# Will this change to a Trainium2 kernel pass its check?

The kernel runs 3 model parts in a row (whispd, granmoe, helium) on the 8 cores of one Trainium2 chip. It is written with Tile and Bass and kept as a source tree under src/, which a build step joins into one file. The check builds it, runs it in the instruction-level simulator with the race detector on, and compares the outputs with a reference. The source before the change passes.

## The change

~~~diff
--- a/src/granmoe/experts.py
+++ b/src/granmoe/experts.py
@@ -51,13 +51,12 @@
     wait(k, k.pe, ("moe.hid_t", e + 1))
     if e == 0:
         residual(k)
-    for n in (0, 1):
-        for c in range(4):
-            if n == 0:
-                need(k, k.pe, index, f"wd{e}.{c}")
+    for c in range(4):
+        need(k, k.pe, index, f"wd{e}.{c}")
+        for n in (0, 1):
             last = chain(k.pe, k.ps[n][:, :], [(t.hidden_t[:, e % 2, c, :], getattr(t, f"wd{e}")[:, c, 512 * n : 512 * n + 512])])
-        if e == EXPERTS - 1:
-            last.then_inc(k.sem("moe.y"), 1)
+            if e == EXPERTS - 1 and c == 3:
+                last.then_inc(k.sem("moe.y"), 1)
 def emit(k, index):
     products(k, 0, ORDERS[0][:4], index)
     tokens.sums(k)
--- a/src/helium/attend.py
+++ b/src/helium/attend.py
@@ -11,7 +11,7 @@
     wait(k, k.pe, ("hel.dve", 5), ("hel.act", 4))
     chain(k.pe, k.ps[3][0:PAIRS, 0:B], [(flat(t.q_rot), t.k_new[:])], opens=True).then_inc(k.sem("hel.s"), 1)
     for b in range(B):
-        last = chain(k.pe, k.ps[2][:, b:PAIRS:32], [(t.keys_t[:, b, 0:E], t.q_rot[:, :, b])], opens=b == 0)
+        last = chain(k.pe, k.ps[2][:, b:PAIRS:32], [(t.keys_t[:, b, :], t.q_rot[:, :, b])], opens=b == 0)
     last.then_inc(k.sem("hel.pe"), 1)
     wait(k, k.dve, ("hel.s", 1))
     k.dve.scalar_tensor_tensor(out=t.newest[:], in0=k.ps[3][0:PAIRS, 0:B], scalar=1.0, in1=t.batch[:], op0=MUL, op1=MUL, accum_out=t.s_new[:]).then_inc(h, 1)
--- a/src/helium/cache.py
+++ b/src/helium/cache.py
@@ -31,5 +31,6 @@
     engine = k.act if n == 1 else k.dve
     wait(k, engine, ("cache.turned", n + 1), ("mlp.down", 2))
     copy = engine.copy if n == 1 else engine.tensor_copy
-    copy(out=t.keys_t[:, GROUP * n : GROUP * n + GROUP, 0:E], in_=bank[:, :].rearrange("e (b s) -> e b s", b=GROUP)).then_inc(k.sem("cache.copied" if n == 1 else "cache.copied_dve"), 1)
+    out = t.keys_t[:].rearrange("e b s -> e (b s)").rearrange("e (p i) -> e i p", i=24)[:, GROUP * n : GROUP * n + GROUP, :]
+    copy(out=out, in_=bank[:, :].rearrange("e (i p) -> e i p", i=GROUP)).then_inc(k.sem("cache.copied" if n == 1 else "cache.copied_dve"), 1)
 
--- a/src/helium/loads.py
+++ b/src/helium/loads.py
@@ -9,9 +9,10 @@
         rows += [(out[odd:128:2, :], src) for odd in (0, 1)]
     return rows
 def caches(k):
-    out = []
-    for name in ("k", "v"):
-        src, dst = k.ins[f"helium_{name}_past"].rearrange("b o s e -> s (b o) e"), getattr(k.t, name + "_cache")
+    t, out = k.t, []
+    for name, pattern in (("k", "b o s e -> (b o s) e"), ("v", "b o s e -> s (b o) e")):
+        src, dst = k.ins[f"helium_{name}_past"].rearrange(pattern), getattr(t, name + "_cache")
+        src = src.rearrange("(p i) e -> p i e", i=24) if name == "k" else src
         out += [Load(f"{name}_cache.{n}", dst[:, 8 * n : 8 * n + 8, :], src[:, 8 * n : 8 * n + 8, :], READ_OUT) for n in range(3)]
     return out
 def weights(k):
--- a/src/helium/plan.py
+++ b/src/helium/plan.py
@@ -9,7 +9,7 @@
     ("k_cache", [128, 24, 128], BF16),
     ("v_cache", [128, 24, 128], BF16),
     ("woh", [128, 16, 256], BF16),
-    ("keys_t", [128, 24, 130], BF16),
+    ("keys_t", [128, 24, 128], BF16),
     ("q_rot", [128, 2, 32], BF16),
     ("x2_in", [24, 1024], BF16),
     ("x2", [24, 1024], BF16),
--- a/src/pace.py
+++ b/src/pace.py
@@ -1,7 +1,7 @@
 from src.common.stream import RING
 STEPS = (
     ("wco.0", 6, ()),
-    ("wup.2", 8, (("kv.vals", 6),)),
+    ("wup.4", 8, (("kv.vals", 6),)),
     ("wd0.0", 8, (("cross.mix_t", 1),)),
     ("wd1.0", 8, (("mlp.part", 2),)),
     ("wd1.2", 8, (("hand.act", 1), ("hand.dve", 1))),
--- a/src/schedule.py
+++ b/src/schedule.py
@@ -90,8 +90,8 @@
         cross_kv.values_copied(k, i)
         if i == 2:
             out_proj.seed_x(k, index)
-        if i % 2:
-            cross_kv.piece(k, i // 2)
+        if i != 2:
+            cross_kv.piece(k, max(i - 2, 0))
         if i == 3:
             cross_q.seed(k)
             norms.other_gains(k)
@@ -155,7 +155,7 @@
     output.emit(k, index)
 def settle_whispd(k):
     within = exchange.WITHIN
-    exchange.left(k, k.pool, ("heads", within), *((f"kv.in{n}", 2 * exchange.ACROSS) for n in range(len(cross_kv.PIECES))), ("heads2", within), ("slices", within))
+    exchange.left(k, k.pool, ("heads", within), *((f"kv.in{n}", count) for n, count in enumerate(cross_kv.ARRIVED)), ("heads2", within), ("slices", within))
     exchange.left_by_some(k, "y0t", 2 * within, handover.READERS)
     exchange.left_by_some(k, "y0", 8, handover.READERS)
     exchange.left_by_some(k, "y0_rest", 8, handover.OTHERS)
--- a/src/whispd/cross_attn.py
+++ b/src/whispd/cross_attn.py
@@ -5,7 +5,7 @@
 from src.common.order import wait
 from src.common.transpose import turn
 from src.whispd.config import E, HEADS, ROWS, SCALE, TILES, WIDE
-from src.whispd.cross_kv import values
+from src.whispd.cross_kv import ARRIVED, values
 ROUNDS = 3
 ORDER = tuple((h, j) for h in range(HEADS) for j in range(ROUNDS))
 RING = 2
@@ -15,8 +15,8 @@
     bank = k.ps[2 + n % RING]
     if n < ORDER.index((0, j)) + 1:
         wait(k, k.pe, *(((("cq.act", 2), ("kv.keys", 8), ("consts.below", 12)), (("kv.keys", 12),), ())[j]))
-        for piece in ((), (0,), (1, 2))[j]:
-            exchange.landed(k, k.pe, f"kv.in{piece}", 2 * exchange.ACROSS)
+        if j:
+            exchange.landed(k, k.pe, f"kv.in{j - 1}", ARRIVED[j - 1])
     if n >= RING:
         wait(k, k.pe, ("cross.max", n - RING + 1))
     chain(k.pe, bank[0:ROWS, :].rearrange("q (i r) -> q i r", i=4), [(t.queries_c[:, h, :], t.keys_c[:, 4 * j : 4 * j + 4, h, :])], opens=True).then_inc(k.sem("cross.s"), 1)
--- a/src/whispd/cross_kv.py
+++ b/src/whispd/cross_kv.py
@@ -7,7 +7,8 @@
 from src.whispd.config import E, HEADS, WIDE
 from src.whispd.qkv import pair_and_third
 OWN = 6
-PIECES = ((0, 2), (2, 4), (4, 6))
+PIECES = ((0, 2, 0), (2, 4, 1), (4, 5, 1), (5, 6, 1))
+ARRIVED = [2 * exchange.ACROSS * sum(n == m for _, _, m in PIECES) for n in (0, 1)]
 KEYS = (6, 0, 6, 5, 6, 5)
 VALUES = (0, 2, 3, 2, 3, 2)
 def values(t, i):
@@ -44,10 +45,10 @@
     by_head = k.ps[VALUES[i]][:, 0:192].rearrange("r (h e) -> r h e", h=HEADS)
     k.act.copy(out=values(k.t, i)[:, :, 0:E], in_=by_head).then_inc(k.sem("kv.vals"), 1)
 def piece(k, n):
-    t, (lo, hi) = k.t, PIECES[n]
+    t, (lo, hi, count) = k.t, PIECES[n]
     wait(k, k.pool, ("kv.keys", 2 * hi), ("kv.vals", hi))
     flat = lambda ap: ap.rearrange("p i h e -> p (i h e)")
-    exchange.across_halves(k, f"kv.in{n}", [
+    exchange.across_halves(k, f"kv.in{count}", [
         (flat(t.keys_c[0:E, OWN + lo : OWN + hi]), flat(t.keys_c[0:E, lo:hi])),
         tuple(t.values_c[:, a + lo : a + hi].rearrange("p i w -> p (i w)") for a in (OWN, 0)),
     ])
--- a/src/whispd/mlp.py
+++ b/src/whispd/mlp.py
@@ -5,7 +5,7 @@
 from src.common.prenorm import ORDER, ready
 from src.common.stream import need
 from src.whispd.config import B_DOWN, B_UP, ROWS
-from src.whispd.cross_kv import PIECES
+from src.whispd.cross_kv import ARRIVED
 from src.whispd.out_proj import HALVES
 def seed(k):
     t = k.t
@@ -26,7 +26,7 @@
             last = chain(k.pe, _hidden(k, m), [(t.wup[:, c, 128 * m : 128 * m + 128], t.h_t[:, c, 0:96])])
         if m % 3 == 2:
             last.then_inc(k.sem("mlp.up"), 1)
-    exchange.left(k, k.act, *((f"kv.in{n}", 2 * exchange.ACROSS) for n in range(len(PIECES))))
+    exchange.left(k, k.act, *((f"kv.in{n}", count) for n, count in enumerate(ARRIVED)))
     for i in range(2):
         wait(k, k.act, ("mlp.up", i + 1))
         k.act.activation(out=t.hid_t[:, 3 * i : 3 * i + 3, :], in_=k.ps[4 + i][:, 0:288].rearrange("f (m q) -> f m q", m=3), func=FN.Gelu_apprx_tanh).then_inc(k.sem("mlp.act"), 1)
~~~

## Review

The diff splits the whispd key and value exchange into four pieces counted on two semaphores and turns the helium key cache load into a new row order. What do src/whispd/cross_kv.py's surrounding lines show about who writes keys_c and values_c, and which waits stand before each piece?

~~~text
$ cat -n src/whispd/cross_kv.py | sed -n '1,60p'
1	from src.common import exchange
2	from src.common.matmul import chain
3	from src.common.order import wait
4	from src.common.stream import need
5	from src.common.transpose import turn
6	from src.whispd import biases
7	from src.whispd.config import E, HEADS, WIDE
8	from src.whispd.qkv import pair_and_third
9	OWN = 6
10	PIECES = ((0, 2), (2, 4), (4, 6))
11	KEYS = (6, 0, 6, 5, 6, 5)
12	VALUES = (0, 2, 3, 2, 3, 2)
13	def values(t, i):
14	    return t.values_c[:, i, 0 : HEADS * WIDE].rearrange("p (h e) -> p h e", h=HEADS)
15	def turned(k, i, index):
16	    t = k.t
17	    need(k, k.pe, index, f"mem.{(0, 1, 1, 3, 3, 3)[i]}")
18	    wait(k, k.pe, ("kv.mem_t", i))
19	    turn(k.pe, [(k.pb[7][:, c * 128 : c * 128 + 128], t.mem[:, i, c:768:6]) for c in range(6)], t.ident).then_inc(k.sem("kv.turned"), 1)
20	def lifted(k, i):
21	    t = k.t
22	    wait(k, k.act, ("kv.turned", i + 1), ("kv.pv", max(i - 1, 0)))
23	    k.act.copy(out=t.mem_t[:, i % 2], in_=k.pb[7][:, 0:768].rearrange("p (c r) -> p c r", c=6)).then_inc(k.sem("kv.mem_t"), 1)
24	def product_keys(k, i, index):
25	    t, ps, mem_t = k.t, k.ps[KEYS[i]], k.t.mem_t[:, i % 2]
26	    if i == 0:
27	        need(k, k.pe, index, "wck.0")
28	        wait(k, k.pe, ("bias.dve", 2))
29	    wait(k, k.pe, ("kv.keys", max(2 * i - 2, 0)), ("kv.mem_t", i + 1))
30	    for n, (out, cols) in enumerate(pair_and_third(ps, 128)):
31	        last = chain(k.pe, out, [(t.wck[:, c, cols], mem_t[:, c, :]) for c in range(6)], opens=n == 0)
32	    last.then_inc(k.sem("kv.pk"), 1)
33	def product_values(k, i, index):
34	    t, mem_t = k.t, k.t.mem_t[:, i % 2]
35	    if i == 0:
36	        need(k, k.pe, index, "wcv.0")
37	    wait(k, k.pe, ("kv.vals", max(i - 1, 0)), ("kv.mem_t", i + 1))
38	    chain(k.pe, k.ps[VALUES[i]][:, 0:192], [(mem_t[:, c, :], t.wcv[:, c, :]) for c in range(6)], opens=True).then_inc(k.sem("kv.pv"), 1)
39	def keys_copied(k, i):
40	    wait(k, k.dve, ("kv.pk", i + 1), ("bias.dve", 2))
41	    biases.keys_out(k, k.t.keys_c[0:E, i], k.ps[KEYS[i]], 0, 128, k.sem("kv.keys"))
42	def values_copied(k, i):
43	    wait(k, k.act, ("kv.pv", i + 1))
44	    by_head = k.ps[VALUES[i]][:, 0:192].rearrange("r (h e) -> r h e", h=HEADS)
45	    k.act.copy(out=values(k.t, i)[:, :, 0:E], in_=by_head).then_inc(k.sem("kv.vals"), 1)
46	def piece(k, n):
47	    t, (lo, hi) = k.t, PIECES[n]
48	    wait(k, k.pool, ("kv.keys", 2 * hi), ("kv.vals", hi))
49	    flat = lambda ap: ap.rearrange("p i h e -> p (i h e)")
50	    exchange.across_halves(k, f"kv.in{n}", [
51	        (flat(t.keys_c[0:E, OWN + lo : OWN + hi]), flat(t.keys_c[0:E, lo:hi])),
52	        tuple(t.values_c[:, a + lo : a + hi].rearrange("p i w -> p (i w)") for a in (OWN, 0)),
53	    ])
~~~

Lines 46-53 show piece waits for kv.keys 2*hi and kv.vals hi on k.pool, then sends through exchange.across_halves. Which i values reach the changed schedule.py call max(i - 2, 0), and what stands around it?

~~~text
$ cat -n src/schedule.py | sed -n '44,122p'
44	    wait(k, k.pe, ("consts.pool", 1), ("consts.dve", 2))
45	    warm.spin(k, 30, bank=3)
46	    norms.statistics(k, index)
47	    norms.normalize(k)
48	    cross_kv.turned(k, 0, index)
49	    cross_kv.lifted(k, 0)
50	    norms.first_gains(k)
51	    qkv.seed(k)
52	    biases.keys(k)
53	    warm.spin(k, 7, bank=1)
54	    norms.turn_in(k)
55	    cross_kv.product_keys(k, 0, index)
56	    cross_kv.keys_copied(k, 0)
57	    consts.below_keys(k, 3, 6)
58	    cross_kv.product_values(k, 0, index)
59	    cross_kv.values_copied(k, 0)
60	    qkv.queries(k, index)
61	    qkv.keys(k, index)
62	    qkv.values(k, index)
63	    self_attn.scores(k)
64	    self_attn.maxima(k)
65	    cross_kv.turned(k, 1, index)
66	    cross_kv.lifted(k, 1)
67	    consts.below_keys(k, 6, 12)
68	    warm.spin(k, 6, bank=0)
69	    self_attn.rows(k)
70	    biases.values(k)
71	    self_attn.shift(k)
72	    warm.spin(k, 5, bank=0)
73	    self_attn.mix(k)
74	    cross_kv.product_keys(k, 1, index)
75	    warm.spin(k, 8, bank=3)
76	    self_attn.turned(k)
77	    cross_kv.keys_copied(k, 1)
78	    out_proj.gather(k, "heads", t.mix_t, t.mix_all, ("self.dve", 7))
79	    source_tiles(k, index)
80	    out_proj.project(k, "heads", index, "wo", t.mix_all)
81	def source_tiles(k, index):
82	    for i in range(1, 6):
83	        if i < 5:
84	            cross_kv.turned(k, i + 1, index)
85	            cross_kv.lifted(k, i + 1)
86	        if i > 1:
87	            cross_kv.product_keys(k, i, index)
88	            cross_kv.keys_copied(k, i)
89	        cross_kv.product_values(k, i, index)
90	        cross_kv.values_copied(k, i)
91	        if i == 2:
92	            out_proj.seed_x(k, index)
93	        if i % 2:
94	            cross_kv.piece(k, i // 2)
95	        if i == 3:
96	            cross_q.seed(k)
97	            norms.other_gains(k)
98	def cross_attention(k, index):
99	    t = k.t
100	    wait(k, k.pe, ("kv.keys", 12))
101	    warm.spin(k, 24, bank=6)
102	    norms.before_cross(k)
103	    cross_q.emit(k, index)
104	    warm.spin(k, 8, bank=6)
105	    cross_attn.emit(k, lambda: out_proj.seed_bias(k))
106	    cross_attn.finish(k)
107	    out_proj.gather(k, "heads2", t.mix_t2, t.mix_all2, ("cross.mix_t", 1))
108	    warm.spin(k, 34, bank=3)
109	    mlp.seed(k)
110	    granmoe_tokens.gain(k)
111	    consts.emit_folds(k)
112	    cache.rotation(k)
113	    out_proj.project(k, "heads2", index, "wco", t.mix_all2)
114	def feed_forward(k, index):
115	    warm.spin(k, NORM, bank=3)
116	    norms.before_mlp(k)
117	    tables.gelu(k)
118	    mlp.up(k, index)
119	    mlp.quarter(k)
120	    tables.logs(k)
121	    mlp.down(k, index)
122	    handover.scatter(k)
~~~

Lines 82-94 show i running from 1 to 5, so pieces 0, 1, 2, 3 go out at i = 1, 3, 4, 5 in order. Who calls exchange.across_halves, landed and left on kv.in across src/?

~~~text
$ grep -rnE 'across_halves|def landed|def left|ACROSS\b|kv\.in|PIECES|keys_t\b|k_cache|"?cache\.(turned|copied)|wup\.[0-9]|READ_OUT|HELIUM_CACHE' src
src/pace.py:4:    ("wup.2", 8, (("kv.vals", 6),)),
src/schedule.py:158:    exchange.left(k, k.pool, ("heads", within), *((f"kv.in{n}", 2 * exchange.ACROSS) for n in range(len(cross_kv.PIECES))), ("heads2", within), ("slices", within))
src/common/exchange.py:5:ACROSS = 16
src/common/exchange.py:17:def across_halves(k, name, moves):
src/common/exchange.py:30:def landed(k, engine, name, count=LANDED):
src/common/exchange.py:32:def left(k, engine, *sends):
src/common/exchange.py:42:def left_by_some(k, name, count, ranks):
src/whispd/cross_attn.py:19:            exchange.landed(k, k.pe, f"kv.in{piece}", 2 * exchange.ACROSS)
src/whispd/cross_kv.py:10:PIECES = ((0, 2), (2, 4), (4, 6))
src/whispd/cross_kv.py:47:    t, (lo, hi) = k.t, PIECES[n]
src/whispd/cross_kv.py:50:    exchange.across_halves(k, f"kv.in{n}", [
src/whispd/mlp.py:8:from src.whispd.cross_kv import PIECES
src/whispd/mlp.py:29:    exchange.left(k, k.act, *((f"kv.in{n}", 2 * exchange.ACROSS) for n in range(len(PIECES))))
src/helium/plan.py:9:    ("k_cache", [128, 24, 128], BF16),
src/helium/plan.py:12:    ("keys_t", [128, 24, 130], BF16),
src/helium/cache.py:29:    need(k, k.pe, index, f"k_cache.{n}")
src/helium/cache.py:30:    turn(k.pe, [(bank[:, E * i : E * i + E], t.k_cache[:, GROUP * n + i, :]) for i in range(GROUP)], t.ident).then_inc(k.sem("cache.turned"), 1)
src/helium/cache.py:32:    wait(k, engine, ("cache.turned", n + 1), ("mlp.down", 2))
src/helium/cache.py:34:    copy(out=t.keys_t[:, GROUP * n : GROUP * n + GROUP, 0:E], in_=bank[:, :].rearrange("e (b s) -> e b s", b=GROUP)).then_inc(k.sem("cache.copied" if n == 1 else "cache.copied_dve"), 1)
src/helium/loads.py:2:READ_OUT = (("heads.pe", 2),)
src/helium/loads.py:3:READ_OUT2 = (("cq.pe", 1), ("heads2.pe", 2))
src/helium/loads.py:15:        out += [Load(f"{name}_cache.{n}", dst[:, 8 * n : 8 * n + 8, :], src[:, 8 * n : 8 * n + 8, :], READ_OUT) for n in range(3)]
src/helium/loads.py:26:            out.append(Load(f"w{name}_h.{i}", dst[:, h, c : c + n, :], src[:, h, c : c + n, :], READ_OUT))
src/helium/loads.py:28:    after, src = (*READ_OUT2, ("x2t", 16)), k.ins["helium_w_o"].rearrange("(j p) n -> p j n", p=128)
src/helium/attend.py:14:        last = chain(k.pe, k.ps[2][:, b:PAIRS:32], [(t.keys_t[:, b, 0:E], t.q_rot[:, :, b])], opens=b == 0)
src/helium/qkv.py:25:    wait(k, pe, ("cache.copied_dve", 1))
src/helium/qkv.py:37:    wait(k, pe, ("hel.dve", 3), ("rot.dve", 8), ("cache.copied_dve", 2), ("cache.copied", 1))
~~~

The diff's lines use across_halves, landed and left of src/common/exchange.py. What do the lines of that file show on counts?

~~~text
$ cat -n src/common/exchange.py | sed -n '1,80p'
1	from src.common import routes
2	LANDED = 16
3	EACH = 8
4	WITHIN = 4 * EACH
5	ACROSS = 16
6	ROOT = 0
7	def meet(k):
8	    k.pool.remote_sem_update_broadcast(k.sem("meet"), k.sem("meet.left"), replica_group_size=8)
9	def gather(k, name, out, src, pattern, **sizes):
10	    return k.pool.remote_dma_broadcast_einops(out, src, k.sem(name), k.sem(name + ".left"), repeat=pattern, sizes=sizes or None)
11	def scatter(k, name, out, src, pattern, **sizes):
12	    return k.pool.remote_dma_broadcast_einops(out, src, k.sem(name), k.sem(name + ".left"), rearrange=pattern, sizes=sizes or None)
13	def within_half(k, name, out_src):
14	    for arm, rank in routes.arms(k):
15	        for to in routes.by_distance(rank, range(routes.half(rank), 8, 2)):
16	            routes.send(k, arm, to, routes.engines(rank, to), *out_src(routes.group(rank), routes.group(to)), name)
17	def across_halves(k, name, moves):
18	    for arm, rank in routes.arms(k):
19	        for out, src in moves:
20	            routes.send(k, arm, rank ^ 1, routes.ALL, out, src, name)
21	def to_all(k, name, out_src_of_rank):
22	    for arm, rank in routes.arms(k):
23	        if move := out_src_of_rank(rank):
24	            for to in routes.by_distance(rank, range(8)):
25	                routes.send(k, arm, to, routes.engines(rank, to), *move, name)
26	def to_root(k, name, out_src_of_rank):
27	    for arm, rank in routes.arms(k):
28	        if move := out_src_of_rank(rank):
29	            routes.send(k, arm, ROOT, routes.engines(rank, ROOT), *move, name)
30	def landed(k, engine, name, count=LANDED):
31	    engine.wait_ge(k.sem(name), count)
32	def left(k, engine, *sends):
33	    for name, count in sends:
34	        engine.wait_ge(k.sem(name + ".left"), count)
35	def at_root(k, *arrivals):
36	    for _, rank in routes.arms(k):
37	        if rank == ROOT:
38	            for name, count in arrivals:
39	                landed(k, k.pool, name, count)
40	def out(k, name):
41	    k.pool.nop().then_inc(k.sem(f"out.{name}"), 1)
42	def left_by_some(k, name, count, ranks):
43	    for _, rank in routes.arms(k):
44	        if rank in ranks:
45	            left(k, k.pool, (name, count))
46	def blank_elsewhere(k, *tensors):
47	    for _, rank in routes.arms(k):
48	        for i, tensor in enumerate(tensors if rank != ROOT else ()):
49	            k.pool.wait_ge(k.sem("blank"), i)
50	            k.pool.memset(tensor[:], 0.0).then_inc(k.sem("blank"), 1)
51	            k.pool.wait_ge(k.sem("blank"), i + 1)
~~~

Lines 17-20 send each move with one send; line 31 waits for at least a count. Hazards: arena overlap from the smaller keys_t and the earlier wup.2, interleaved keys_t writes, moe.y, kv.in counts. Where do src/ lines name keys_t, wup, STEPS, moe.y and the placing of plans?

~~~text
$ grep -rnE 'keys_t\b|"?wup|STEPS|moe\.y"|PLAN|plan\b|arena|opens=|q_rot|residual\(|GROUP\b|keys_c' src
src/main.py:2:from src.common import arena
src/main.py:3:from src.common import plan as shared
src/main.py:6:from src.granmoe import plan as granmoe_plan
src/main.py:8:from src.helium import plan as helium_plan
src/main.py:10:from src.whispd import plan as whispd_plan
src/main.py:15:    slab, banks = arena.slab(nc)
src/main.py:17:        k = Context(tc, ins, psum, shared.PLACES + whispd_plan.PLACES + granmoe_plan.PLACES + helium_plan.PLACES)
src/main.py:18:        with_y0 = {name for name, *_ in whispd_plan.PLACES}
src/pace.py:2:STEPS = (
src/pace.py:4:    ("wup.2", 8, (("kv.vals", 6),)),
src/pace.py:11:    steps, ahead, even = {name: (n, after) for name, n, after in STEPS}, loads[0].ahead, RING
src/schedule.py:56:    cross_kv.keys_copied(k, 0)
src/schedule.py:77:    cross_kv.keys_copied(k, 1)
src/schedule.py:88:            cross_kv.keys_copied(k, i)
src/schedule.py:153:    output.residual(k)
src/common/consts.py:28:    k.dve.memset(k.t.keys_c[64:128, lo:hi], 1.0).then_inc(k.sem("consts.below"), hi - lo)
src/common/plan.py:1:from src.common.arena import lay
src/common/matmul.py:1:def chain(pe, out, pairs, opens=False):
src/common/matmul.py:6:def row(pe, out, ones, bias, opens=False):
src/common/context.py:2:from src.common import arena
src/common/context.py:8:        self.t = arena.place(nc, placings)
src/common/context.py:9:        self.ps, self.pb = arena.banks(psum)
src/common/prenorm.py:55:def residual(k, name, tile, gain, bias, bank, out):
src/whispd/cross_attn.py:22:    chain(k.pe, bank[0:ROWS, :].rearrange("q (i r) -> q i r", i=4), [(t.queries_c[:, h, :], t.keys_c[:, 4 * j : 4 * j + 4, h, :])], opens=True).then_inc(k.sem("cross.s"), 1)
src/whispd/cross_attn.py:43:        last = k.pe.matmul(bank[:, i * 96 : i * 96 + 96], lhsT=t.keys_c[:, 4 * j + i, h, :], rhs=t.queries_c[:, h, :], start=i == 0, stop=True, skip_group_check=True)
src/whispd/cross_attn.py:55:        last = chain(k.pe, _mixed(k, h), [(t.probs_c[:, h, i, :], values(t, i)[:, h, :])], opens=h in (0, HEADS - 1) and i == 0)
src/whispd/cross_q.py:11:        row(k.pe, out, k.t.rows[0:1, B_CQ + cols.start : B_CQ + cols.stop], k.t.ones[0:1, 0:96], opens=i == 0)
src/whispd/cross_kv.py:31:        last = chain(k.pe, out, [(t.wck[:, c, cols], mem_t[:, c, :]) for c in range(6)], opens=n == 0)
src/whispd/cross_kv.py:38:    chain(k.pe, k.ps[VALUES[i]][:, 0:192], [(mem_t[:, c, :], t.wcv[:, c, :]) for c in range(6)], opens=True).then_inc(k.sem("kv.pv"), 1)
src/whispd/cross_kv.py:39:def keys_copied(k, i):
src/whispd/cross_kv.py:41:    biases.keys_out(k, k.t.keys_c[0:E, i], k.ps[KEYS[i]], 0, 128, k.sem("kv.keys"))
src/whispd/cross_kv.py:51:        (flat(t.keys_c[0:E, OWN + lo : OWN + hi]), flat(t.keys_c[0:E, lo:hi])),
src/whispd/handover.py:28:        last = chain(k.pe, k.ps[2][:, OWN * s : OWN * s + OWN], [(t.slices[:, first : first + 127 * step + 1 : step], t.fold24[:])], opens=s == 0)
src/whispd/handover.py:36:        chain(k.pe, k.ps[bank][0:OWN, 0 : hi - lo], [(t.fold24[:], t.slices[:, lo:hi])], opens=True).then_inc(k.sem("hand.pe"), 1)
src/whispd/mlp.py:13:        row(k.pe, _hidden(k, m), t.rows[0:1, B_UP + 128 * m : B_UP + 128 * m + 128], t.ones[0:1, 0:96], opens=m % 3 == 0)
src/whispd/mlp.py:15:        row(k.pe, k.ps[6 + bank][0:ROWS, 0 : hi - lo], t.quarter[0:1, 0:96], t.rows[0:1, B_DOWN + lo : B_DOWN + hi], opens=True)
src/whispd/mlp.py:21:        need(k, k.pe, index, f"wup.{i}")
src/whispd/mlp.py:26:            last = chain(k.pe, _hidden(k, m), [(t.wup[:, c, 128 * m : 128 * m + 128], t.h_t[:, c, 0:96])])
src/whispd/biases.py:10:            last = row(k.pe, bank[at : at + E, column : column + 1], t.rows[0:1, first + h * E : first + h * E + E], t.ones[0:1, 0:1], opens=column < 2)
src/whispd/biases.py:20:        last = row(k.pe, bank[:, 192 * n : 192 * n + 192], t.ones[0:1, 0:128], t.rows[0:1, first : first + 192], opens=n == 0)
(92 lines in all)
~~~

The output was capped at 40 of 92 lines, so keys_t and moe.y rest open; it does show src/main.py 15-18 and src/common/context.py 8 placing every plan through arena. How does arena lay bytes, so what do keys_t's 96 fewer bytes per partition move?

~~~text
$ cat -n src/common/arena.py | sed -n '1,60p'
1	import math
2	from types import SimpleNamespace
3	from concourse import mybir
4	from src.common.kinds import BF16, F32, width
5	FIRST, END = 16512, 229344
6	REGIONS = {}
7	_at = 0
8	for _name, _size in (("stream", 59904), ("experts", 98304), ("consts", 11904), ("state", 42720)):
9	    REGIONS[_name] = (_at, _size)
10	    _at += _size
11	assert FIRST + _at <= END, FIRST + _at
12	def lay(region, start, rows):
13	    out, at = [], start
14	    for name, shape, dtype in rows:
15	        size = math.prod(shape[1:]) * width(dtype)
16	        out.append((name, shape, dtype, region, at))
17	        at += -(-size // 32) * 32
18	    assert at <= REGIONS[region][1], (region, start, at)
19	    return out, at
20	def place(nc, placings):
21	    t = SimpleNamespace()
22	    for name, shape, dtype, region, at in placings:
23	        tensor = nc.alloc_sbuf_tensor_at(name, list(shape), dtype, offset=FIRST + REGIONS[region][0] + at)
24	        setattr(t, name, tensor)
25	    return t
26	def banks(psum):
27	    wide = psum[:, :].bitcast(BF16)
28	    f32 = [psum[:, 512 * b : 512 * (b + 1)] for b in range(8)]
29	    b16 = [wide[:, 1024 * b : 1024 * (b + 1)] for b in range(8)]
30	    return f32, b16
31	def slab(nc):
32	    return (
33	        nc.sbuf_tensor("slab", [128, END - FIRST], mybir.dt.uint8),
34	        nc.psum_tensor("banks", [128, 8 * 512], F32),
35	    )
~~~

The diff shrinks keys_t in src/helium/plan.py, whose tiles src/main.py line 17 hands to the placing. Where in that plan does keys_t stand, which tiles come after it, and is there a start address?

~~~text
$ cat -n src/helium/plan.py | sed -n '1,60p'
1	from src.common.arena import lay
2	from src.common.kinds import BF16, F32
3	from src.granmoe import plan as before
4	from src.whispd import plan as whispd
5	STREAM, _ = lay("stream", 0, [
6	    ("wq_h", [128, 16, 256], BF16),
7	    ("wk_h", [128, 16, 128], BF16),
8	    ("wv_h", [128, 16, 128], BF16),
9	    ("k_cache", [128, 24, 128], BF16),
10	    ("v_cache", [128, 24, 128], BF16),
11	    ("woh", [128, 16, 256], BF16),
12	    ("keys_t", [128, 24, 130], BF16),
13	    ("q_rot", [128, 2, 32], BF16),
14	    ("x2_in", [24, 1024], BF16),
15	    ("x2", [24, 1024], BF16),
16	    ("x2_t", [128, 8, 24], BF16),
17	    ("mix_ht", [128, 2, 24], BF16),
18	    ("mix_hall", [128, 16, 24], BF16),
19	    ("y_t", [128, 2, 24], BF16),
20	    ("y_own", [24, 256], BF16),
21	    ("y2", [24, 8, 256], BF16),
22	])
23	CONSTS, _ = lay("consts", before.CONSTS_END, [
24	    ("hel_gain_in", [128, 16], BF16),
25	    ("hel_gain", [128, 16], F32),
26	    ("cos_in", [128, 1], BF16),
27	    ("sin_in", [128, 1], BF16),
28	    ("turn_by", [128, 4], F32),
29	    ("turned_cos", [128, 128], BF16),
30	    ("turn_all", [128, 128], BF16),
31	])
32	LOW, LOW_END = lay("state", before.LOW_END, [
33	    ("h_h", [128, 16, 24], BF16),
34	    ("x2_own_t", [128, 24], BF16),
35	    ("squares", [128, 192], BF16),
36	    ("hel_rstd", [128, 24], F32),
37	    ("qk_t", [128, 72], BF16),
38	    ("v_t", [128, 24], BF16),
39	    ("v_new", [24, 128], BF16),
40	    ("k_new", [128, 24], BF16),
41	    ("s_hi", [128, 2, 32], BF16),
42	    ("s_lo", [128, 2, 32], BF16),
43	    ("s_new", [64, 1], F32),
44	    ("hel_max", [64, 1], F32),
45	    ("hel_sum", [64, 1], F32),
46	    ("weights", [64, 129], F32),
47	    ("shares", [64, 129], BF16),
48	    ("shares_t", [128, 24, 2], BF16),
49	    ("newest", [64, 24], BF16),
50	    ("newest_t", [24, 24, 2], BF16),
51	    ("ones_all", [128, 128], BF16),
52	])
53	assert LOW_END <= whispd.AT["keys_c"]
54	PLACES = STREAM + CONSTS + LOW
~~~

Line 17 of src/common/arena.py packs in order at 32-byte steps, and keys_t sits at 36864 in stream, ending 43104 before and 43008 now, so q_rot and later tiles move down 96 bytes. Which src/whispd/plan.py tiles share those stream bytes, and where does wup lie?

~~~text
$ cat -n src/whispd/plan.py | sed -n '1,80p'
1	from src.common import plan as shared
2	from src.common.arena import lay
3	from src.common.kinds import BF16, F32
4	STREAM, _ = lay("stream", 0, [
5	    ("wq", [128, 6, 192], BF16),
6	    ("wk", [128, 6, 192], BF16),
7	    ("wv", [128, 6, 192], BF16),
8	    ("mem", [128, 6, 768], BF16),
9	    ("wck", [128, 6, 192], BF16),
10	    ("wcv", [128, 6, 192], BF16),
11	    ("wo", [128, 6, 768], BF16),
12	    ("wcq", [128, 6, 192], BF16),
13	    ("wco", [128, 6, 768], BF16),
14	    ("wup", [128, 6, 768], BF16),
15	    ("wdown", [128, 6, 768], BF16),
16	])
17	CONSTS, CONSTS_END = lay("consts", shared.END, [
18	    ("rows", [1, 3456], BF16),
19	    ("gains_in", [128, 36], BF16),
20	    ("gains", [128, 36], F32),
21	    ("k_bias", [128, 2, 3], F32),
22	    ("v_bias", [128, 2, 192], BF16),
23	])
24	STATE, STATE_END = lay("state", 0, [
25	    ("x", [97, 2, 768], BF16),
26	    ("xn", [96, 2, 768], BF16),
27	    ("h_t", [128, 6, 192], BF16),
28	    ("ln_stats", [96, 2, 2, 6], F32),
29	    ("ln_mean", [96, 2, 2], F32),
30	    ("ln_rstd", [96, 2], F32),
31	    ("ln_shift", [96, 1], F32),
32	    ("neg", [96, 3], BF16),
33	    ("neg9", [96, 9], F32),
34	    ("inverse", [96, 3], F32),
35	    ("queries", [128, 3, 96], BF16),
36	    ("keys", [128, 3, 192], BF16),
37	    ("values", [96, 2, 3, 65], BF16),
38	    ("probs", [96, 2, 288], BF16),
39	    ("mixed", [96, 192], BF16),
40	    ("mix_t", [32, 576], BF16),
41	    ("mix_all", [128, 6, 96], BF16),
42	    ("queries_c", [128, 3, 96], BF16),
43	    ("keys_c", [128, 12, 3, 128], BF16),
44	    ("values_c", [128, 12, 208], BF16),
45	    ("mem_t", [128, 2, 6, 128], BF16),
46	    ("mix_t2", [32, 576], BF16),
47	    ("mix_all2", [128, 6, 96], BF16),
48	    ("slices", [96, 768], BF16),
49	    ("y0", [128, 768], BF16),
50	])
51	AT = {name: at for name, _, _, _, at in STATE}
52	OVER_X, _ = lay("state", AT["x"], [("probs_c", [128, 3, 12, 96], BF16)])
53	OVER_PROBS, _ = lay("state", AT["x"], [("quarter_x", [96, 768], F32)])
54	OVER_KEYS, _ = lay("state", AT["keys_c"], [
55	    ("hid_t", [128, 6, 96], BF16),
56	    ("part", [96, 768], BF16),
57	])
58	OWN, OVER_END = lay("state", AT["keys_c"] + 7680, [("own", [24, 768], BF16)])
59	AT |= {name: at for name, _, _, _, at in OVER_KEYS}
60	assert OVER_END <= AT["values_c"]
61	OVER_MEM, _ = lay("state", AT["mem_t"] + 1536, [("y0_rest", [64, 768], BF16)])
62	PLACES = STREAM + CONSTS + STATE + OWN + OVER_MEM + OVER_X + OVER_PROBS + OVER_KEYS
~~~

Summing rows, wup holds stream bytes 41472 to 50688; q_rot moves from 43104 to 43008, still inside it, so that overlap keeps the same partner there. Lines 26-30 of src/common/arena.py make ps[b] and pb[b] two views of the same bank b, for eight banks. Which bank does src/helium/cache.py's changed copy read, and what are GROUP and its waits?

~~~text
$ cat -n src/helium/cache.py | sed -n '1,40p'
1	from src.common.kinds import ADD, FREE, MUL
2	from src.common.order import wait
3	from src.common.stream import need
4	from src.common.transpose import turn
5	from src.helium.config import E
6	GROUP = 8
7	def zeros(k):
8	    wait(k, k.pool, ("mlp.down", 2))
9	    for i, (tensor, value) in enumerate(((k.t.q_rot, 0.0), (k.t.s_hi, 0.0), (k.t.s_lo, 0.0), (k.t.ones_all, 1.0))):
10	        wait(k, k.pool, ("cache.zero", i))
11	        k.pool.memset(tensor[:], value).then_inc(k.sem("cache.zero"), 1)
12	def rotation(k):
13	    t, dve, d = k.t, k.dve, k.sem("rot.dve")
14	    even, odd = slice(0, 127, 2), slice(1, 128, 2)
15	    wait(k, dve, ("vec.helium", 80))
16	    dve.tensor_copy(out=t.hel_gain[:], in_=t.hel_gain_in[:]).then_inc(d, 1)
17	    dve.tensor_reduce(out=t.turn_by[:, 0:1], in_=t.ident[:, even], axis=FREE, op=ADD).then_inc(d, 1)
18	    dve.tensor_copy(out=t.turn_by[:, 3:4], in_=t.cos_in[:]).then_inc(d, 1)
19	    dve.wait_ge(d, 3)
20	    dve.tensor_scalar(out=t.turn_by[:, 1:2], in0=t.turn_by[:, 0:1], scalar1=2.0, scalar2=-1.0, op0=MUL, op1=ADD).then_inc(d, 1)
21	    dve.wait_ge(d, 4)
22	    dve.tensor_tensor(out=t.turn_by[:, 2:3], in0=t.turn_by[:, 1:2], in1=t.sin_in[:], op=MUL).then_inc(d, 1)
23	    dve.tensor_scalar(out=t.turned_cos[:], in0=t.ident[:], scalar1=t.turn_by[:, 3:4], scalar2=None, op0=MUL).then_inc(d, 1)
24	    dve.wait_ge(d, 6)
25	    for out, src in ((even, odd), (odd, even)):
26	        dve.scalar_tensor_tensor(out=t.turn_all[:, out], in0=t.ident[:, src], scalar=t.turn_by[:, 2:3], in1=t.turned_cos[:, out], op0=MUL, op1=ADD).then_inc(d, 1)
27	def keys(k, n, index):
28	    t, bank = k.t, k.pb[5 + n]
29	    need(k, k.pe, index, f"k_cache.{n}")
30	    turn(k.pe, [(bank[:, E * i : E * i + E], t.k_cache[:, GROUP * n + i, :]) for i in range(GROUP)], t.ident).then_inc(k.sem("cache.turned"), 1)
31	    engine = k.act if n == 1 else k.dve
32	    wait(k, engine, ("cache.turned", n + 1), ("mlp.down", 2))
33	    copy = engine.copy if n == 1 else engine.tensor_copy
34	    copy(out=t.keys_t[:, GROUP * n : GROUP * n + GROUP, 0:E], in_=bank[:, :].rearrange("e (b s) -> e b s", b=GROUP)).then_inc(k.sem("cache.copied" if n == 1 else "cache.copied_dve"), 1)
~~~

Line 28 of src/helium/cache.py uses pb[5 + n], GROUP is 8, and line 32 waits for cache.turned n + 1 and mlp.down 2. The rows p * 24 + i come out in flat order. In the experts hunk, which line opens banks 0 and 1, and which counts release hidden_t and the wd tiles?

~~~text
$ cat -n src/granmoe/experts.py | sed -n '1,80p'
1	from src.common import exchange
2	from src.common.kinds import FN, MUL, ds
3	from src.common.matmul import chain
4	from src.common.order import wait
5	from src.common.stream import need
6	from src.common.transpose import turn
7	from src.granmoe import fold, tokens
8	from src.granmoe.config import EXPERTS
9	from src.granmoe.loads import block
10	ORDERS = (tokens.ORDER, *((2, 3, 4, 5, 0, 1),) * (EXPERTS - 1))
11	def products(k, e, slots, index):
12	    t, ring, order = k.t, e % 2, ORDERS[e]
13	    seen = {(w, block(slot)) for w in ("wg", "wu") for slot in order[: order.index(slots[0])]}
14	    for slot in slots:
15	        if e == 0:
16	            wait(k, k.pe, ("mlp.act", 2), ("mlp.part", 2))
17	            tokens.ready(k, k.pe, slot)
18	        if slot == 0:
19	            wait(k, k.pe, ("moe.fd", 4 * e + 4))
20	        for w, bank, done, used in (("wg", 4, "moe.g", "moe.silu"), ("wu", 6, "moe.u", "moe.hid")):
21	            if slot == order[0] and e >= 2:
22	                wait(k, k.pe, (used, e - 1))
23	            if (w, block(slot)) not in seen:
24	                need(k, k.pe, index, f"{w}{e}.{block(slot)}")
25	                seen.add((w, block(slot)))
26	            last = k.pe.matmul(k.ps[bank + ring][:, :], lhsT=t.h_m[:, slot, 0:128], rhs=getattr(t, f"{w}{e}")[:, slot, :], start=slot == order[0], stop=slot == order[-1], skip_group_check=True)
27	            if slot == order[-1]:
28	                last.then_inc(k.sem(done), 1)
29	def hidden(k, e):
30	    t, ring = k.t, e % 2
31	    wait(k, k.act, ("moe.g", e + 1), ("moe.hid", max(e - 1, 0)), ("moe.rs", 2))
32	    k.act.activation(out=t.silu[:, ring, :], in_=k.ps[4 + ring][:, :], func=FN.Silu, scale=t.moe_rstd[:, 0:1]).then_inc(k.sem("moe.silu"), 1)
33	    wait(k, k.dve, ("moe.u", e + 1), ("moe.silu", e + 1), ("moe.t", max(e - 1, 0)), ("moe.gated", 1))
34	    k.dve.scalar_tensor_tensor(out=t.hidden[:, ring, :], in0=k.ps[6 + ring][:, :], scalar=t.gated[:, e : e + 1], in1=t.silu[:, ring, :], op0=MUL, op1=MUL).then_inc(k.sem("moe.hid"), 1)
35	def turned(k, e):
36	    t, ring = k.t, e % 2
37	    wait(k, k.pe, ("moe.hid", e + 1), ("moe.hid_t", max(e - 1, 0)))
38	    turn(k.pe, [(k.pb[2 + ring][:, 128 * c : 128 * c + 128], t.hidden[:, ring, c:512:4]) for c in range(4)], t.ident).then_inc(k.sem("moe.t"), 1)
39	    wait(k, k.dve, ("moe.t", e + 1))
40	    if e == 0:
41	        exchange.left(k, k.dve, *((name, exchange.WITHIN) for name in ("slices", "heads", "heads2")))
42	    k.dve.tensor_copy(out=t.hidden_t[:, ring], in_=k.pb[2 + ring][:, 0:512].rearrange("f (c t) -> f c t", c=4)).then_inc(k.sem("moe.hid_t"), 1)
43	def residual(k):
44	    t = k.t
45	    wait(k, k.pe, ("consts.dve", 9), ("hand.act", 1), ("hand.dve", 1))
46	    place = t.strip[:, ds(k.at.pe_place, 128)]
47	    for out, lo, opens in ((k.ps[0][:, 0:512], 0, True), (k.ps[1][:, 0:256], 512, True), (k.ps[1][:, 256:512], 0, False)):
48	        chain(k.pe, out, [(place, t.own[:, lo : lo + out.shape[-1]])], opens)
49	def down(k, e, index):
50	    t = k.t
51	    wait(k, k.pe, ("moe.hid_t", e + 1))
52	    if e == 0:
53	        residual(k)
54	    for n in (0, 1):
55	        for c in range(4):
56	            if n == 0:
57	                need(k, k.pe, index, f"wd{e}.{c}")
58	            last = chain(k.pe, k.ps[n][:, :], [(t.hidden_t[:, e % 2, c, :], getattr(t, f"wd{e}")[:, c, 512 * n : 512 * n + 512])])
59	        if e == EXPERTS - 1:
60	            last.then_inc(k.sem("moe.y"), 1)
61	def emit(k, index):
62	    products(k, 0, ORDERS[0][:4], index)
63	    tokens.sums(k)
64	    products(k, 0, ORDERS[0][4:], index)
65	    hidden(k, 0)
66	    for e in range(1, EXPERTS):
67	        products(k, e, ORDERS[e][:4], index)
68	        turned(k, e - 1)
69	        products(k, e, ORDERS[e][4:], index)
70	        hidden(k, e)
71	        if e + 1 < EXPERTS:
72	            fold.expert(k, e + 1, index)
73	        down(k, e - 1, index)
74	    turned(k, EXPERTS - 1)
75	    down(k, EXPERTS - 1, index)
~~~

Line 47 opens banks 0 and 1 in residual before either loop; the next write to the same half of hidden_t comes after the down that read it on PE, by lines 35-42 and 66-75; those lines show no release of wd tiles. In the pace hunk, how does src/pace.py use a step's number and waits, and must wup.4 name a load?

~~~text
$ cat -n src/pace.py | sed -n '1,45p'
1	from src.common.stream import RING
2	STEPS = (
3	    ("wco.0", 6, ()),
4	    ("wup.2", 8, (("kv.vals", 6),)),
5	    ("wd0.0", 8, (("cross.mix_t", 1),)),
6	    ("wd1.0", 8, (("mlp.part", 2),)),
7	    ("wd1.2", 8, (("hand.act", 1), ("hand.dve", 1))),
8	)
9	EVEN = ("wd0.0", 6)
10	def set(loads):
11	    steps, ahead, even = {name: (n, after) for name, n, after in STEPS}, loads[0].ahead, RING
12	    for load in loads:
13	        ahead, after = steps.pop(load.name, (ahead, ()))
14	        even = EVEN[1] if load.name == EVEN[0] else even
15	        load.ahead, load.even, load.after = ahead, min(ahead, even), (*after, *load.after)
16	    assert not steps, steps
~~~

Line 16 of src/pace.py asserts that each step names a load, so wup.4 must be one. Do the lay and Load lines across src/ show that name, and do they show any further tile in stream that the 96-byte shift after keys_t could touch? The detector's view of interleaved writes stays open.

~~~text
$ grep -rnE 'lay\("|Load\(|wup|"moe\.y"|EXPERTS =|"x2t"|\("up"|in \(0, 2, 4\)|range\(0, 6, 2\)' src
src/pace.py:4:    ("wup.2", 8, (("kv.vals", 6),)),
src/schedule.py:168:    exchange.left(k, k.pool, ("meet", 16), ("x2_in", 16), ("x2t", 16), ("x2", 16), ("y1_in", 16), ("mix_h", 16), ("y1", 8), ("y2", 8))
src/common/plan.py:3:PLACES, END = lay("consts", 0, [
src/whispd/mlp.py:21:        need(k, k.pe, index, f"wup.{i}")
src/whispd/mlp.py:26:            last = chain(k.pe, _hidden(k, m), [(t.wup[:, c, 128 * m : 128 * m + 128], t.h_t[:, c, 0:96])])
src/whispd/plan.py:4:STREAM, _ = lay("stream", 0, [
src/whispd/plan.py:14:    ("wup", [128, 6, 768], BF16),
src/whispd/plan.py:17:CONSTS, CONSTS_END = lay("consts", shared.END, [
src/whispd/plan.py:24:STATE, STATE_END = lay("state", 0, [
src/whispd/plan.py:52:OVER_X, _ = lay("state", AT["x"], [("probs_c", [128, 3, 12, 96], BF16)])
src/whispd/plan.py:53:OVER_PROBS, _ = lay("state", AT["x"], [("quarter_x", [96, 768], F32)])
src/whispd/plan.py:54:OVER_KEYS, _ = lay("state", AT["keys_c"], [
src/whispd/plan.py:58:OWN, OVER_END = lay("state", AT["keys_c"] + 7680, [("own", [24, 768], BF16)])
src/whispd/plan.py:61:OVER_MEM, _ = lay("state", AT["mem_t"] + 1536, [("y0_rest", [64, 768], BF16)])
src/whispd/loads.py:24:    return [Load(f"{dst}.{i}", w[:, n * i : n * i + n, :], src[:, n * i : n * i + n, :]) for i in range(pieces)]
src/whispd/loads.py:27:    mem = [Load(f"mem.{a}", k.t.mem[:, a:b, :], mem[:, a:b, :]) for a, b in ((0, 1), (1, 3), (3, 6))]
src/whispd/loads.py:29:    down = [Load(f"wdown.{m}", k.t.wdown[:, m, :], down[:, m, :]) for m in range(6)]
src/whispd/loads.py:31:        Load("x", k.t.x[0:96], k.ins["whispd_x"].rearrange("(p r) d -> r p d", p=2)),
src/whispd/loads.py:43:        *_rows(k, "wup", "w_up", 6),
src/granmoe/experts.py:60:            last.then_inc(k.sem("moe.y"), 1)
src/granmoe/plan.py:4:EXPERTS, _ = lay("experts", 0, [(f"{n}{e}", [128, 4, 1024] if n == "wd" else [128, 8, 512], BF16) for e in range(4) for n in ("wg", "wu", "wd")])
src/granmoe/plan.py:5:CONSTS, CONSTS_END = lay("consts", before.CONSTS_END, [
src/granmoe/plan.py:12:LOW, LOW_END = lay("state", 0, [
src/granmoe/plan.py:19:HIGH, HIGH_END = lay("state", before.AT["keys_c"], [
src/granmoe/plan.py:25:FAR, FAR_END = lay("state", before.AT["values_c"], [
src/granmoe/plan.py:31:FOLD, _ = lay("state", before.STATE_END, [
src/granmoe/loads.py:16:                out += [Load(f"{short}{e}.{s + c}", dst[:, s + c : s + c + 2, :], rows[:, c : c + 2, :]) for c in range(0, n, 2)]
src/granmoe/loads.py:18:        out += [Load(f"wd{e}.{c}", dst[:, c, :], rows[:, c, :]) for c in range(4)]
src/granmoe/combine.py:6:    wait(k, k.dve, ("moe.y", 1))
src/granmoe/combine.py:8:    wait(k, k.act, ("moe.y", 2))
src/granmoe/combine.py:23:    exchange.gather(k, "x2t", t.x2_t[:], t.x2_own_t[:], "R p x -> S p R x")
src/granmoe/combine.py:33:    exchange.landed(k, k.pool, "x2t")
src/helium/tokens.py:9:    exchange.landed(k, k.dve, "x2t")
src/helium/tokens.py:17:    exchange.landed(k, k.act, "x2t")
src/helium/plan.py:5:STREAM, _ = lay("stream", 0, [
src/helium/plan.py:23:CONSTS, _ = lay("consts", before.CONSTS_END, [
src/helium/plan.py:32:LOW, LOW_END = lay("state", before.LOW_END, [
src/helium/loads.py:15:        out += [Load(f"{name}_cache.{n}", dst[:, 8 * n : 8 * n + 8, :], src[:, 8 * n : 8 * n + 8, :], READ_OUT) for n in range(3)]
src/helium/loads.py:26:            out.append(Load(f"w{name}_h.{i}", dst[:, h, c : c + n, :], src[:, h, c : c + n, :], READ_OUT))
src/helium/loads.py:28:    after, src = (*READ_OUT2, ("x2t", 16)), k.ins["helium_w_o"].rearrange("(j p) n -> p j n", p=128)
(41 lines in all)
~~~

wup is split into six loads, wup.0 to wup.5 (src/whispd/loads.py 24 and 43), so the pace assert is likely met. The printed lay lines name stream in the whispd and helium plans only, though one of 41 lines was cut. Still open: the detector's view of strided writes by k.act and k.dve. Does the changed kernel pass?

## Verdict

1. Cache: k_cache slot (p, i) now holds row 24p+i. src/helium/cache.py line 30 turns slots 8n to 8n+7, and the strided copy restores flat order, so keys_t[:, b, :] is batch b. The waits at cache.py 32 and helium/qkv.py 37 stay; the latter counts all three copies. k.act and k.dve write interleaved, disjoint bytes. The detector's treatment was not read: open, likely harmless.
2. Placement: keys_t starts at 36864 and ends at 43008 instead of 43104. The tiles behind it move 96 bytes. q_rot stays within wup (41472 to 50688), and its memset still waits for mlp.down 2. The remote writers of the later tiles were not all read.
3. Exchange: i = 1, 3, 4, 5 sends pieces 0 to 3. Each has two sends of 16, so kv.in0 reaches 32 and kv.in1 reaches 96. The waits ask for these totals, so no partial arrival meets them. Piece waits follow the copies of the same i, so no cycle shows.
4. Experts: residual opens banks 0 and 1 first (experts.py 47); arena.py 26-30 keeps them separate. Each bank still sums c in order. moe.y rises after c == 3, bank 0 then bank 1, as combine.py 6 and 8 wait.
5. Pace: wup has six pieces, so wup.4 exists. wup.2 loses the kv.vals wait, but no earlier stream tile lies under wup in whispd's plan.
6. The weightiest risk is the interleaved copy; likely exact addresses decide, so the kernel passes.

Forecast: passes.

## The check

~~~text
tile_stack_whispd_granmoe_helium.py: 47 modules, 1737 lines
Relative error of output 0 in the simulator: 4.685e-03
Relative error of output 1 in the simulator: 5.387e-03
Relative error of output 2 in the simulator: 6.384e-03
1 passed
~~~

## What the pass rests on

The check passed with relative errors up to 6.384e-03, so the interleaved copy raised no race. The count on kv.in1, which three pieces now share, is a candidate for what safety rests on. What do docs/ say of the two race names when a wait can be met by only part of the increments?

~~~text
$ grep -rnE 'SemaphoreRace|RaceCondition|[Rr]ace detector|semaphore race' docs
(library or docs, not printed)
~~~

The docs point to src-independent detector rules, for instance docs/trainium-docs/memories/02-psum.md line 206 on bank conflicts, and did not show how a partial count is named. Does lib/concourse define SemaphoreRace, and in which words?

~~~text
$ grep -rnE 'SemaphoreRace|RaceCondition|semaphore race' lib/concourse
(library or docs, not printed)
~~~

The grep pointed to lib/concourse/race_detector.pyi lines 41-54, where SemaphoreRace is a kind of RaceCondition, and to line 141 on descriptors that do not prove completion. Does that stub say how a count met by several increments is judged?

~~~text
$ cat -n lib/concourse/race_detector.pyi | sed -n '90,165p'
(library or docs, not printed)
~~~

The change's third round in src/whispd/cross_attn.py waits for ARRIVED[1], by the diff. Do the lines there show which engine reads the tiles of pieces 1, 2 and 3 after that wait, and whether any other wait on kv.in1 stands near?

~~~text
$ cat -n src/whispd/cross_attn.py | sed -n '10,60p'
10	ORDER = tuple((h, j) for h in range(HEADS) for j in range(ROUNDS))
11	RING = 2
12	SHIFTED = (5, 7)
13	def scores(k, n):
14	    t, (h, j) = k.t, ORDER[n]
15	    bank = k.ps[2 + n % RING]
16	    if n < ORDER.index((0, j)) + 1:
17	        wait(k, k.pe, *(((("cq.act", 2), ("kv.keys", 8), ("consts.below", 12)), (("kv.keys", 12),), ())[j]))
18	        if j:
19	            exchange.landed(k, k.pe, f"kv.in{j - 1}", ARRIVED[j - 1])
20	    if n >= RING:
21	        wait(k, k.pe, ("cross.max", n - RING + 1))
22	    chain(k.pe, bank[0:ROWS, :].rearrange("q (i r) -> q i r", i=4), [(t.queries_c[:, h, :], t.keys_c[:, 4 * j : 4 * j + 4, h, :])], opens=True).then_inc(k.sem("cross.s"), 1)
23	    k.dve.wait_ge(k.sem("cross.s"), n + 1)
24	    at = ROUNDS * h + j
25	    softmax.negated_max(k.dve, t.neg9[:, at : at + 1], bank[0:ROWS, :]).then_inc(k.sem("cross.max"), 1)
26	    if j == ROUNDS - 1:
27	        k.dve.wait_ge(k.sem("cross.max"), n + 1)
28	        k.dve.tensor_reduce(out=t.neg[:, h : h + 1], in_=t.neg9[:, 3 * h : 3 * h + 3], axis=FREE, op=mybir.AluOpType.min).then_inc(k.sem("cross.min"), 1)
29	def max_row(k, h):
30	    t = k.t
31	    wait(k, k.pe, ("cross.min", h + 1), ("cross.row", h))
32	    src = k.ps[4][E : E + 1, h * 96 : h * 96 + 96]
33	    softmax.max_row(k.pe, src, t.neg[:, h : h + 1], t.ident).then_inc(k.sem("cross.r"), 1)
34	def row_copy(k, h):
35	    k.act.wait_ge(k.sem("cross.r"), h + 1)
36	    k.act.copy(out=k.t.queries_c[E : E + 1, h, :], in_=k.ps[4][E : E + 1, h * 96 : h * 96 + 96]).then_inc(k.sem("cross.row"), 1)
37	def shifted(k, h, j):
38	    t, u = k.t, ROUNDS * h + j
39	    bank = k.ps[SHIFTED[u % 2]]
40	    wait(k, k.pe, ("cross.exp", u - 1) if u >= 2 else ("kv.vals", 6))
41	    wait(k, k.pe, ("cross.row", h + 1))
42	    for i in range(4):
43	        last = k.pe.matmul(bank[:, i * 96 : i * 96 + 96], lhsT=t.keys_c[:, 4 * j + i, h, :], rhs=t.queries_c[:, h, :], start=i == 0, stop=True, skip_group_check=True)
44	    last.then_inc(k.sem("cross.st"), 1)
45	    k.act.wait_ge(k.sem("cross.st"), u + 1)
46	    out = t.probs_c[:, h, 4 * j : 4 * j + 4, :]
47	    softmax.weights(k.act, out, bank[:, 0:384].rearrange("r (i q) -> r i q", i=4), SCALE).then_inc(k.sem("cross.exp"), 1)
48	def _mixed(k, h):
49	    return k.ps[3 if h == HEADS - 1 else 6][0:ROWS, h * WIDE : h * WIDE + WIDE]
50	def mix(k, h):
51	    t = k.t
52	    for i in range(TILES):
53	        if i % 4 == 0:
54	            wait(k, k.pe, ("cross.exp", ROUNDS * h + i // 4 + 1))
55	        last = chain(k.pe, _mixed(k, h), [(t.probs_c[:, h, i, :], values(t, i)[:, h, :])], opens=h in (0, HEADS - 1) and i == 0)
56	    if h > 0:
57	        last.then_inc(k.sem("cross.pv"), 1)
58	def emit(k, beside):
59	    for n in range(4):
60	        scores(k, n)
~~~

The stub lines did not say how a shared count is judged, but src/whispd/cross_attn.py line 19 stands before line 22, where k.pe reads keys_c tiles 8 to 11, and that span holds no other kv.in wait. Does lowering only that count from 96 to 32 make the check fail?

Line 19 of src/whispd/cross_attn.py makes k.pe wait for all 96 increments on kv.in1: three pieces, each with two sends of 16. That total proves that every tile of pieces 1, 2 and 3 has arrived from the other core before line 22 reads keys_c tiles 8 to 11. With the count at 32, increments from different sends of the three pieces can meet the wait, so it no longer proves which tiles landed. The race detector should stop the run, likely with SemaphoreRace.

~~~diff
--- a/src/whispd/cross_attn.py
+++ b/src/whispd/cross_attn.py
@@ -16,7 +16,7 @@
     if n < ORDER.index((0, j)) + 1:
         wait(k, k.pe, *(((("cq.act", 2), ("kv.keys", 8), ("consts.below", 12)), (("kv.keys", 12),), ())[j]))
         if j:
-            exchange.landed(k, k.pe, f"kv.in{j - 1}", ARRIVED[j - 1])
+            exchange.landed(k, k.pe, f"kv.in{j - 1}", 2 * exchange.ACROSS)
     if n >= RING:
         wait(k, k.pe, ("cross.max", n - RING + 1))
     chain(k.pe, bank[0:ROWS, :].rearrange("q (i r) -> q i r", i=4), [(t.queries_c[:, h, :], t.keys_c[:, 4 * j : 4 * j + 4, h, :])], opens=True).then_inc(k.sem("cross.s"), 1)
~~~

The build should go through and the simulator run should stop with a race report, likely SemaphoreRace on kv.in1, or else a RaceCondition between a remote write to keys_c and the read by k.pe.

~~~text
tile_stack_whispd_granmoe_helium.py: 47 modules, 1737 lines
E   concourse.bass_interp.WorkerRaceCondition: Worker process crashed during simulation: 1 (exit code 1), 2 (exit code 1), 3 (exit code 1), 4 (exit code 1), 5 (exit code 1), 6 (exit code 1), 7 (exit code 1), 8 (exit code 1)
E   Worker 1 raised bass_rust.SemaphoreRace: PE (I-9986) waits for semaphore $158 kv.in1 >= 32, which can be met by core 1 (I-5174) (incremented it to 16), core 1 (I-5175) (incremented it to 32) and also by core 1 (I-8330) (incremented it to 80), core 1 (I-8331) (incremented it to 96): on hardware the wait may pass after either.
E   (The other workers' errors are in this exception's `raised`, and on stderr.)
1 failed
~~~

## Why

In the changed src/whispd/cross_kv.py, pieces 1, 2 and 3 all count on kv.in1, with two sends of 16 each, so ARRIVED[1] is 96. In the third round, line 19 of src/whispd/cross_attn.py has k.pe wait for that total before line 22 reads keys_c tiles 8 to 11. With 96 the check passed; with only that count lowered to 32 it failed with SemaphoreRace: worker 1's wait could be met by core 1's increments to 16 and 32, and also by those to 80 and 96. These runs do not isolate the keys_t layout with its strided copy, the experts order or the pace step. In the source before the change and in the version that passed, k.pe's kv.in waits asked for each semaphore's full total and held; the wait for 32 of 96 failed.

Read before the verdict: src/whispd/cross_kv.py:1-60, src/schedule.py:44-122, src/common/exchange.py:1-80, src/common/arena.py:1-60, src/helium/plan.py:1-60, src/whispd/plan.py:1-80, src/helium/cache.py:1-40, src/granmoe/experts.py:1-80, src/pace.py:1-45.
